# Will this change to a Trainium2 kernel pass its check?

The kernel runs 3 model parts in a row (internlm, longf, tinymoe) on the 8 cores of one Trainium2 chip. It is written with Tile and Bass and kept as a source tree under src/, which a build step joins into one file. The check builds it, runs it in the instruction-level simulator with the race detector on, and compares the outputs with a reference. The source before the change passes.

## The change

~~~diff
--- a/src/common/norms.py
+++ b/src/common/norms.py
@@ -10,17 +10,18 @@
     for n in range(parts):
         nc.vector.bn_stats(scratch[:, 6 * n : 6 * n + 6], z[:, n * size : (n + 1) * size])
     nc.vector.bn_aggr(out, scratch[:, : 6 * parts])
-def spread(nc, out, z, mean, root, shift):
-    nc.vector.scalar_tensor_tensor(shift, mean, -1.0, root, ALU.mult, ALU.mult)
-    nc.scalar.activation(out, z, FN.Identity, bias=shift, scale=root)
 def layer_norm(nc, out, z, gain, bias, eps, scratch, wide, half):
-    rows = z.shape[0]
+    rows, size = z.shape[0], z.shape[-1] // 2
     stats, mine, root, shift = (scratch[:rows, a:b] for a, b in ((0, 12), (12, 14), (14, 15), (15, 16)))
     row_stats(nc, mine, z, stats)
     inverse_root(nc, root, mine[:, 1:2], eps, half[:rows, :])
-    spread(nc, wide, z, mine[:, 0:1], root, shift)
-    nc.vector.tensor_tensor(wide, wide, gain, ALU.mult)
-    nc.vector.tensor_tensor(out, wide, bias, ALU.add)
+    nc.vector.scalar_tensor_tensor(shift, mine[:, 0:1], -1.0, root, ALU.mult, ALU.mult)
+    parts = [slice(n * size, (n + 1) * size) for n in range(2)]
+    for part in parts:
+        nc.scalar.activation(wide[:, part], z[:, part], FN.Identity, bias=shift, scale=root)
+    for part in parts:
+        nc.vector.tensor_tensor(wide[:, part], wide[:, part], gain[:, part], ALU.mult)
+        nc.vector.tensor_tensor(out[:, part], wide[:, part], bias[:, part], ALU.add)
 def layer_norm_pairs(nc, out, z, gain, bias, eps, scratch, wide, half):
     stats, mine, other, total = scratch[:, 0:6], scratch[:, 6:8], scratch[:, 8:10], scratch[:, 10:12]
     gap, square, var, root, mean, shift = (scratch[:, n : n + 1] for n in range(12, 18))
@@ -33,13 +34,14 @@
     nc.vector.scalar_tensor_tensor(var, total[:, 1:2], 0.5, square, ALU.mult, ALU.add)
     inverse_root(nc, root, var, eps, half)
     nc.vector.tensor_single_scalar(mean, total[:, 0:1], 0.5, ALU.mult)
-    spread(nc, wide, z, mean, root, shift)
+    nc.vector.scalar_tensor_tensor(shift, mean, -1.0, root, ALU.mult, ALU.mult)
+    nc.scalar.activation(wide, z, FN.Identity, bias=shift, scale=root)
     for h in range(2):
         rows, columns = slice(64 * h, 64 * h + 64), slice(z.shape[-1] * h, z.shape[-1] * (h + 1))
         nc.vector.tensor_tensor(wide[rows], wide[rows], gain[rows, columns], ALU.mult)
         nc.vector.tensor_tensor(out[rows], wide[rows], bias[rows, columns], ALU.add)
-def add_parts(nc, out, parts):
-    nc.vector.tensor_tensor(parts[:, 0:4, :], parts[:, 0:4, :], parts[:, 4:8, :], ALU.add)
-    nc.vector.tensor_tensor(parts[:, 0:2, :], parts[:, 0:2, :], parts[:, 2:4, :], ALU.add)
-    nc.vector.tensor_tensor(out, parts[:, 0, :], parts[:, 1, :], ALU.add)
+def add_parts(engine, out, parts):
+    engine.tensor_tensor(parts[:, 0:4, :], parts[:, 0:4, :], parts[:, 4:8, :], ALU.add)
+    engine.tensor_tensor(parts[:, 0:2, :], parts[:, 0:2, :], parts[:, 2:4, :], ALU.add)
+    engine.tensor_tensor(out, parts[:, 0, :], parts[:, 1, :], ALU.add)
 
--- a/src/longf/near.py
+++ b/src/longf/near.py
@@ -56,7 +56,7 @@
         copy(k.nc, engine, part[:], plan.near_down[:, columns])
         link.gather(parts[:], part[:], "R t c -> S t R c")
 def finish(k, plan):
-    for columns, parts in zip(COLUMNS, plan.near_parts):
-        add_parts(k.nc, plan.near_sum[:, columns], parts[:])
+    for columns, parts, engine in zip(COLUMNS, plan.near_parts, (k.nc.vector, k.nc.gpsimd)):
+        add_parts(engine, plan.near_sum[:, columns], parts[:])
     norm(k, plan, plan.near_y[:], plan.near_sum[:], "m")
 
--- a/src/longf/own.py
+++ b/src/longf/own.py
@@ -37,7 +37,7 @@
 def scatter_parts(link, plan):
     link.scatter(plan.parts[:], plan.part[:].rearrange("p r s t -> p r (s t)"), "R p S c -> S p R c")
 def finish(k, link, plan):
-    add_parts(k.nc, plan.total[:].rearrange("p s t -> p (s t)"), plan.parts[:])
+    add_parts(k.nc.vector, plan.total[:].rearrange("p s t -> p (s t)"), plan.parts[:])
     bank = k.lone.take("flip", [P, BLOCKS, P], BF16)
     for s in range(STEPS):
         h, b = divmod(s, BLOCKS)
--- a/src/longf/plan.py
+++ b/src/longf/plan.py
@@ -17,24 +17,25 @@
         self._near(k)
         self._own(k)
     def _attention(self, k):
-        s = k.area(WORK, WORK_END)
-        self.xT = s.ring("x2T", [P, STEPS, P], BF16, 2, "attn2")
+        s = k.area(EARLY, LATE)
+        self.weights = s.ring("weights2", [P, 3, P], BF16, 4, "attn2-crit2")
+        self.weightsT = s.ring("weights2T", [P, 3, P], BF16, 4, "attn2-crit2")
+        self.small = s.ring("small2", [P, 4, HEADS], F32, 4, "attn2-crit2")
         self.qkv = s.take("qkv2", [P, TILES, QKV], BF16, "attn2-crit2")
         self.qkT = s.take("qk2T", [P, 2, TOKENS], BF16, "attn2-crit2")
-        self.small = s.ring("small2", [P, 4, HEADS], F32, 4, "attn2-crit2")
+        s = k.area(WORK, WORK_END - 1760)
         self.mix = s.take("mix2", [P, TOKENS], BF16, "attn2-ffn2")
+        self.mix_all = s.take("mix2_all", [P, CORES, OWN], BF16, "attn2-ffn2")
+        self.near_wide = s.take("near_wide", [NEAR, WIDTH], BF16, "crit2")
+        self.weighted, self.flipped = {}, {}
+    def _near(self, k):
+        s = k.area(LATE, LATE + 12_288)
+        self.xT = s.ring("x2T", [P, STEPS, P], BF16, 2, "attn2")
         self.near_mix = s.take("near_mix", [P, NEAR], BF16, "attn2-crit2")
         self.near_mix_all = s.take("near_mix_all", [P, CORES, NEAR], BF16, "attn2-crit2")
-        self.mix_all = s.take("mix2_all", [P, CORES, OWN], BF16, "attn2-ffn2")
         self.near_mask = s.take("near_mask", [NEAR, NEAR_TILES * P], BF16, "attn2-crit2")
         self.picks = [s.take("pick", [P, NEAR], BF16, "attn2-crit2") for _ in range(2)]
         self.near_hidden = s.take("near_hidden", [P, HIDDEN_STEPS, NEAR], BF16, "crit2")
-        self.weighted, self.flipped = {}, {}
-    def _near(self, k):
-        s = k.area(EARLY, LATE)
-        self.weights = s.ring("weights2", [P, 3, P], BF16, 4, "attn2-crit2")
-        self.weightsT = s.ring("weights2T", [P, 3, P], BF16, 4, "attn2-crit2")
-        self.near_wide = s.take("near_wide", [NEAR, WIDTH], BF16, "crit2")
         self.near_mid = s.take("near_mid", [NEAR, WIDTH], BF16, "crit2")
         self.near_midT = s.take("near_midT", [P, STEPS, NEAR], BF16, "crit2")
         self.near_part = [s.take("near_part", [NEAR, width], BF16, "crit2") for width in NEAR_PARTS]
--- a/src/schedule.py
+++ b/src/schedule.py
@@ -44,7 +44,7 @@
         self.k.stream.load(loads, self.mark)
     def begin(self):
         self.load(loads1.first_loads(self.k, self.one))
-        self.connect([t[:] for t in self.one.mix_all + self.one.y_all], 2 * TILES1)
+        self.connect([t[:] for t in self.one.mix_all[:-1] + self.one.y_all[:-1]], 2 * (TILES1 - 1))
     def internlm(self):
         k, p = self.k, self.one
         return {
@@ -66,7 +66,8 @@
             tokens2.keep_rows(k, p, self.one, j)
             tokens2.flip_tokens(k, p, self.one, j)
         def near_links():
-            self.connect([t[:] for t in (p.near_mix_all, *p.near_parts)], 3, "near")
+            last = (self.one.mix_all[-1], self.one.y_all[-1])
+            self.connect([t[:] for t in (p.near_mix_all, *p.near_parts, *last)], 5, "near")
         def last_links():
             arrivals = (p.mix_all, p.midT_all, p.parts, self.three.parts, self.three.y_all)
             self.connect([t[:] for t in arrivals] + [p.y_rows[:, :]], 6, "last")
--- a/src/score.py
+++ b/src/score.py
@@ -4,19 +4,19 @@
 J20 T0 J21 K1 V0 J22 F3 S1 J23 R4 C
 J30 T1 J31 K2 V1 J32 F4 S2 J33
 J40 T2 J41 K3 V2 J42 S3 J43 y3 O1 T3
-K4 V3 g0 g1 g2 g3 S4 O2 O3 T4 V4 N
+K4 V3 O2 O0 S4 O3
 """
 CROSSING = """
-O0 X0 P0 H0 X1 P1 H1 O4 Q0 w0 y3
+X0 P0 H0 X1 P1 H1 Q0 N y2
 """
 LONGF = """
-X2 x1 U1@1 U2@1 U3@1 P2 H2 a0 n0 M B a1 a2 t0 v0 X3 P3 H3 y2
-n1 x2 E1@2 U4@2 U0@2 y4
-n2 n3 n4 w1 n5 t1 v1 w2 t2 v2 y2
-n6 Q1 w3 t3 v3 W o0
+X2 x1 U1@1 U2@1 U3@1 P2 H2 a0 n0 T4 a1 a2 V4 g0 g1
+n1 x2 E1@2 g2 g3 y2
+n2 n3 n4 n5 O4 B M w0 t0 v0 w1 X3 P3 H3 t1 v1
+n6 Q1 w2 x3 U4@3 U0@3 Y0@3 E2@3 w3 t2 v2 y4 t3 v3 W o0
 """
 TINYMOE = """
-m0 x3 Y0@3 E2@3 m1 L0 m2 A0 Y1 Y2 L1 D0 A1 E3 Y3 o1 L2 D1 A2 E4 Y4 o2 D2 L3 A3 D3
-u0 u1 u2 d0 d1 d2 d3 d4 d5 o3 L4 A4 D4 Z0 o4 Z1 Z2
+m0 m1 L0 m2 A0 Y1 Y2 L1 o1 D0 A1 E3 Y3 L2 o2 D1 A2 E4 Y4 D2
+u0 u1 u2 d0 d1 d2 d3 d4 d5 o3 L3 A3 D3 L4 A4 D4 Z0 o4 Z1 Z2
 """
 
--- a/src/tinymoe/plan.py
+++ b/src/tinymoe/plan.py
@@ -6,7 +6,7 @@
 PLACES = (
     (A, "attn1-moe", A + 2 * MATRIX, "attn1-moe"),
     (B, "load-moe", B + 2 * MATRIX, "load-moe"),
-    (C + MATRIX, "attn2-moe", C, "moe"),
+    (C + MATRIX, "ffn2-moe", C, "moe"),
     (A, "moe2", A + 2 * MATRIX, "moe2"),
     (B, "moe2", B + 2 * MATRIX, "moe2"),
 )
~~~

## Review

The diff moves attention tiles in src/longf/plan.py between the EARLY, LATE and WORK areas and shrinks the WORK area by 1760. This look asks which tiles with which scopes src/longf/plan.py takes from EARLY, LATE and WORK.

~~~text
$ cat -n src/longf/plan.py | sed -n '1,80p'
1	from src.common.arena import D, Ring
2	from src.common.memory import BIASES, EARLY, GATHERED, LATE, WEIGHTS2, WORK, WORK_END, X_OWN, Y_ALL
3	from src.common.types import BF16, CORES, F32, P
4	from src.longf.config import HALF, HEADS, HIDDEN_STEPS, NEAR, NEAR_PARTS, NEAR_TILES, NORMS, OWN, QKV, ROWS, STEPS, TILES, TOKENS, WIDTH
5	class Plan:
6	    def __init__(self, k):
7	        a = k.arena
8	        s = k.area(WEIGHTS2, X_OWN)
9	        self.w_qkv = s.take("w2_qkv", [P, STEPS, QKV], BF16, "load-attn2")
10	        self.w_o = s.take("w2_o", [P, STEPS, WIDTH], BF16, "load-ffn2")
11	        self.w_up = s.take("w2_up", [P, STEPS, HIDDEN_STEPS * P], BF16, "load-ffn2")
12	        self.w_down = s.take("w2_down", [P, HIDDEN_STEPS, WIDTH], BF16, "load-ffn2")
13	        s = k.area(BIASES, WORK)
14	        self.rows = s.take("rows", [ROWS, WIDTH], BF16, "load-ffn2")
15	        self.b_up = s.take("b_up", [HIDDEN_STEPS, P], BF16, "load-ffn2")
16	        self._attention(k)
17	        self._near(k)
18	        self._own(k)
19	    def _attention(self, k):
20	        s = k.area(WORK, WORK_END)
21	        self.xT = s.ring("x2T", [P, STEPS, P], BF16, 2, "attn2")
22	        self.qkv = s.take("qkv2", [P, TILES, QKV], BF16, "attn2-crit2")
23	        self.qkT = s.take("qk2T", [P, 2, TOKENS], BF16, "attn2-crit2")
24	        self.small = s.ring("small2", [P, 4, HEADS], F32, 4, "attn2-crit2")
25	        self.mix = s.take("mix2", [P, TOKENS], BF16, "attn2-ffn2")
26	        self.near_mix = s.take("near_mix", [P, NEAR], BF16, "attn2-crit2")
27	        self.near_mix_all = s.take("near_mix_all", [P, CORES, NEAR], BF16, "attn2-crit2")
28	        self.mix_all = s.take("mix2_all", [P, CORES, OWN], BF16, "attn2-ffn2")
29	        self.near_mask = s.take("near_mask", [NEAR, NEAR_TILES * P], BF16, "attn2-crit2")
30	        self.picks = [s.take("pick", [P, NEAR], BF16, "attn2-crit2") for _ in range(2)]
31	        self.near_hidden = s.take("near_hidden", [P, HIDDEN_STEPS, NEAR], BF16, "crit2")
32	        self.weighted, self.flipped = {}, {}
33	    def _near(self, k):
34	        s = k.area(EARLY, LATE)
35	        self.weights = s.ring("weights2", [P, 3, P], BF16, 4, "attn2-crit2")
36	        self.weightsT = s.ring("weights2T", [P, 3, P], BF16, 4, "attn2-crit2")
37	        self.near_wide = s.take("near_wide", [NEAR, WIDTH], BF16, "crit2")
38	        self.near_mid = s.take("near_mid", [NEAR, WIDTH], BF16, "crit2")
39	        self.near_midT = s.take("near_midT", [P, STEPS, NEAR], BF16, "crit2")
40	        self.near_part = [s.take("near_part", [NEAR, width], BF16, "crit2") for width in NEAR_PARTS]
41	        s = k.area(D + 1536, GATHERED)
42	        self.norms = s.take("norms", [P, len(NORMS), WIDTH], BF16, "attn2-ffn2")
43	        s = k.area(GATHERED, GATHERED + 12_288)
44	        self.near_parts = [s.take("near_parts", [NEAR, CORES, width], BF16, "attn2-crit2") for width in NEAR_PARTS]
45	        s = k.area(Y_ALL, Y_ALL + 4096)
46	        self.near_sum = s.take("near_sum", [NEAR, WIDTH], F32, "crit2")
47	        s = k.area(WORK_END - 1760, WORK_END)
48	        self.near_y = s.take("near_y", [NEAR, WIDTH], BF16, "crit2-out")
49	        self.scratch = s.ring("scratch2", [P, 24], F32, 2, "crit2-ffn2")
50	    def _own(self, k):
51	        s = k.area(Y_ALL + 12_288, BIASES)
52	        self.part = s.take("part2", [P, CORES, STEPS, OWN], BF16, "ffn2")
53	        self.mid = s.take("mid2", [P, HALF], BF16, "ffn2")
54	        self.midT = s.take("mid2T", [P, STEPS, OWN], BF16, "ffn2")
55	        s = k.area(X_OWN, Y_ALL)
56	        self.sum = s.take("sum2", [P, HALF], F32, "ffn2")
57	        self.total = s.take("total2", [P, STEPS, OWN], BF16, "ffn2")
58	        s = k.area(WEIGHTS2, WEIGHTS2 + 4608)
59	        self.hidden = s.take("hidden2", [P, HIDDEN_STEPS, TOKENS], BF16, "ffn2-out")
60	        self.wide = s.take("wide2", [P, HALF], BF16, "ffn2-out")
61	        self.y = s.take("y2", [P, HALF], BF16, "ffn2-out")
62	        s = k.area(GATHERED + 12_288, GATHERED + 20_480)
63	        self.midT_all = s.take("mid2T_all", [P, CORES, STEPS, OWN], BF16, "attn2-ffn2")
64	        self.x_own = s.take("x2_own", [P, HALF], BF16, "attn2-ffn2")
65	        self.biases = s.take("biases", [P, HIDDEN_STEPS + STEPS], BF16, "attn2-ffn2")
66	        self.eighth = s.take("b_down_eighth", [P, STEPS], F32, "attn2-ffn2")
67	        s = k.area(D + 28_672, D + 36_864)
68	        self.parts = s.take("parts2", [P, CORES, STEPS * OWN], BF16, "attn2-ffn2")
69	        self.x_rows = k.nc.dram_tensor("x2_rows", [TOKENS, WIDTH], BF16)
70	        self.y_rows = k.nc.dram_tensor("y2_rows", [TOKENS, WIDTH], BF16)
~~~

src/longf/plan.py lines 20-49 show the old placements by name, but not the addresses. The names come from src/common/memory.py, imported on line 2. What are the bounds of the EARLY, LATE, WORK, GATHERED and Y_ALL areas?

~~~text
$ cat -n src/common/memory.py | sed -n '1,60p'
1	from src.common.arena import C, D, END
2	from src.common.program import CONSTANTS_END
3	WEIGHTS2 = CONSTANTS_END
4	X_OWN = WEIGHTS2 + 23_040
5	Y_ALL = X_OWN + 2560
6	BIASES = Y_ALL + 5 * 4096
7	WORK = BIASES + 1792
8	WORK_END = END
9	EARLY = C
10	LATE = C + 12_288
11	GATHERED = D + 8192
~~~

The longf plan uses scope names such as attn2-crit2 on lines 9 to 68. This look asks which tiles in src take from an area or arena, and under which scope.

~~~text
$ grep -rnE '\.area\(|arena\.|def take|def ring|PHASES|"attn2|EARLY|LATE\b|"crit2' src
src/tinymoe/experts.py:28:    return [k.arena.psum("down3", [TOKENS, BANK_COLUMNS], F32, bank) for bank in (1, 6, 7)][: WIDTH // BANK_COLUMNS]
src/tinymoe/plan.py:9:    (C + MATRIX, "attn2-moe", C, "moe"),
src/tinymoe/plan.py:21:        s = k.area(Y_ALL, Y_ALL + 12_288)
src/tinymoe/plan.py:28:        s = k.area(WORK + 13_824, WORK_END - 1760)
src/tinymoe/plan.py:35:        s = k.area(Y_ALL - 256, Y_ALL)
src/tinymoe/plan.py:36:        self.gain = s.take("gain3", [P, STEPS // 2, 2], BF16, "attn2-moe2")
src/tinymoe/plan.py:37:        self.gates = s.take("gates", [TOKENS, EXPERTS], BF16, "attn2-moe2")
src/tinymoe/plan.py:38:        s = k.area(GATHERED, GATHERED + 12_288)
src/internlm/plan.py:24:        s = k.area(WORK, WORK_END)
src/common/arena.py:8:PHASES = ("load", "attn1", "proj1", "attn2", "crit2", "ffn2", "moe", "moe2", "out")
src/common/arena.py:21:        first, last = (PHASES.index(x) for x in (life.split("-") * 2)[:2])
src/common/arena.py:45:    def take(self, name, shape, dtype, life):
src/common/arena.py:46:        return self.arena.sbuf(name, shape, dtype, self._room(name, shape, dtype), life)
src/common/arena.py:47:    def ring(self, name, shape, dtype, count, life):
src/common/arena.py:52:    def take(self, name, shape, dtype):
src/common/arena.py:55:        return self.arena.psum(name, shape, dtype, bank)
src/common/arena.py:60:        arena.claim(name, at, self.size * count, life)
src/common/arena.py:61:    def take(self):
src/common/arena.py:64:        return self.arena.put(self.name, self.shape, self.dtype, at)
src/common/memory.py:9:EARLY = C
src/common/memory.py:10:LATE = C + 12_288
src/longf/plan.py:2:from src.common.memory import BIASES, EARLY, GATHERED, LATE, WEIGHTS2, WORK, WORK_END, X_OWN, Y_ALL
src/longf/plan.py:8:        s = k.area(WEIGHTS2, X_OWN)
src/longf/plan.py:13:        s = k.area(BIASES, WORK)
src/longf/plan.py:20:        s = k.area(WORK, WORK_END)
src/longf/plan.py:21:        self.xT = s.ring("x2T", [P, STEPS, P], BF16, 2, "attn2")
src/longf/plan.py:22:        self.qkv = s.take("qkv2", [P, TILES, QKV], BF16, "attn2-crit2")
src/longf/plan.py:23:        self.qkT = s.take("qk2T", [P, 2, TOKENS], BF16, "attn2-crit2")
src/longf/plan.py:24:        self.small = s.ring("small2", [P, 4, HEADS], F32, 4, "attn2-crit2")
src/longf/plan.py:25:        self.mix = s.take("mix2", [P, TOKENS], BF16, "attn2-ffn2")
src/longf/plan.py:26:        self.near_mix = s.take("near_mix", [P, NEAR], BF16, "attn2-crit2")
src/longf/plan.py:27:        self.near_mix_all = s.take("near_mix_all", [P, CORES, NEAR], BF16, "attn2-crit2")
src/longf/plan.py:28:        self.mix_all = s.take("mix2_all", [P, CORES, OWN], BF16, "attn2-ffn2")
src/longf/plan.py:29:        self.near_mask = s.take("near_mask", [NEAR, NEAR_TILES * P], BF16, "attn2-crit2")
src/longf/plan.py:30:        self.picks = [s.take("pick", [P, NEAR], BF16, "attn2-crit2") for _ in range(2)]
src/longf/plan.py:31:        self.near_hidden = s.take("near_hidden", [P, HIDDEN_STEPS, NEAR], BF16, "crit2")
src/longf/plan.py:34:        s = k.area(EARLY, LATE)
src/longf/plan.py:35:        self.weights = s.ring("weights2", [P, 3, P], BF16, 4, "attn2-crit2")
src/longf/plan.py:36:        self.weightsT = s.ring("weights2T", [P, 3, P], BF16, 4, "attn2-crit2")
src/longf/plan.py:37:        self.near_wide = s.take("near_wide", [NEAR, WIDTH], BF16, "crit2")
(62 lines in all)
~~~

The grep listed areas in src/tinymoe/plan.py, src/internlm/plan.py and src/longf/plan.py, and it pointed to src/common/arena.py for the life phases and the claim. src/common/memory.py lines 9-10 put EARLY at C and LATE at C + 12288. What are C, D, END, and does the arena refuse overlapping lives?

~~~text
$ cat -n src/common/arena.py | sed -n '1,68p'
1	from math import prod
2	from src.common.types import BYTES
3	SLOT = 36_864
4	A, B, C, D = (n * SLOT for n in range(4))
5	SMALL = 4 * SLOT
6	END = 212_800
7	BANK = 2048
8	PHASES = ("load", "attn1", "proj1", "attn2", "crit2", "ffn2", "moe", "moe2", "out")
9	def size_of(shape, dtype):
10	    return -(-prod(shape[1:]) * BYTES[dtype] // 32) * 32
11	class Arena:
12	    def __init__(self, tc, stack):
13	        self.pool = stack.enter_context(tc.sbuf_pool(name="arena", bufs=1))
14	        self.banks = stack.enter_context(tc.psum_pool(name="banks", bufs=1))
15	        self.spots = []
16	        self.count = 0
17	    def fresh(self, name):
18	        self.count += 1
19	        return f"{name}_{self.count}"
20	    def claim(self, name, at, size, life):
21	        first, last = (PHASES.index(x) for x in (life.split("-") * 2)[:2])
22	        assert at % 32 == 0 and at + size <= END, (name, at, size)
23	        for other, lo, hi, since, until in self.spots:
24	            clash = at < hi and lo < at + size and first <= until and since <= last
25	            assert not clash, f"{name} and {other} share bytes"
26	        self.spots.append((name, at, at + size, first, last))
27	    def put(self, name, shape, dtype, at):
28	        label = self.fresh(name)
29	        return self.pool.tile(list(shape), dtype, name=label, tag=label, offset=at)
30	    def sbuf(self, name, shape, dtype, at, life):
31	        self.claim(name, at, size_of(shape, dtype), life)
32	        return self.put(name, shape, dtype, at)
33	    def psum(self, name, shape, dtype, bank):
34	        assert bank + -(-prod(shape[1:]) * BYTES[dtype] // BANK) <= 8, name
35	        label = self.fresh(name)
36	        return self.banks.tile(list(shape), dtype, name=label, tag=label, offset=bank * BANK)
37	class Area:
38	    def __init__(self, arena, start, end):
39	        self.arena, self.at, self.end = arena, start, end
40	    def _room(self, name, shape, dtype, count=1):
41	        at = self.at
42	        self.at += size_of(shape, dtype) * count
43	        assert self.at <= self.end, f"{name} ends at {self.at}, past {self.end}"
44	        return at
45	    def take(self, name, shape, dtype, life):
46	        return self.arena.sbuf(name, shape, dtype, self._room(name, shape, dtype), life)
47	    def ring(self, name, shape, dtype, count, life):
48	        return Ring(self.arena, name, shape, dtype, self._room(name, shape, dtype, count), count, life)
49	class Banks:
50	    def __init__(self, arena, banks, width=1):
51	        self.arena, self.places, self.turn = arena, banks[::width], 0
52	    def take(self, name, shape, dtype):
53	        bank = self.places[self.turn % len(self.places)]
54	        self.turn += 1
55	        return self.arena.psum(name, shape, dtype, bank)
56	class Ring:
57	    def __init__(self, arena, name, shape, dtype, at, count, life):
58	        self.arena, self.name, self.shape, self.dtype, self.at, self.count, self.turn = arena, name, list(shape), dtype, at, count, 0
59	        self.size = size_of(shape, dtype)
60	        arena.claim(name, at, self.size * count, life)
61	    def take(self):
62	        at = self.at + self.size * (self.turn % self.count)
63	        self.turn += 1
64	        return self.arena.put(self.name, self.shape, self.dtype, at)
~~~

src/common/memory.py gave the area bases relative to C, D, END and CONSTANTS_END. The grep pointed to line 24 of src/internlm/plan.py for a tile area in WORK. Which internlm tiles occupy C and D, under what life, and is y_all or mix_all of the last tile among them?

~~~text
$ cat -n src/internlm/plan.py | sed -n '1,50p'
1	from src.common.arena import A, C, D, Ring
2	from src.common.memory import BIASES, GATHERED, WORK, WORK_END, X_OWN, Y_ALL
3	from src.common.types import BF16, CORES, F32, P
4	from src.internlm.config import CHUNKS, COLUMNS, HEAD, QUERIES, STEPS, TILES, TURNED, WEIGHTS, WIDTH
5	ORDER = (1, 2, 3, 4, 0)
6	class Plan:
7	    def __init__(self, k):
8	        a = k.arena
9	        tiles = range(TILES)
10	        self.x = [a.sbuf("x", [P, WIDTH], BF16, C + 4096 * i, "load-attn1") for i in tiles]
11	        size, at, self.w = STEPS // CHUNKS, C + 20_480, []
12	        for c in range(CHUNKS):
13	            self.w.append([])
14	            for name, width in WEIGHTS:
15	                self.w[c].append(a.sbuf(name, [P, size, width], BF16, at, "load-attn1"))
16	                at += size * width * 2
17	        self.xT = Ring(a, "xT", [P, STEPS, P], BF16, D, 2, "attn1")
18	        self.mix_all = [a.sbuf("mix_all", [P, CORES, QUERIES, P], BF16, GATHERED + 4096 * i, "load-proj1") for i in tiles]
19	        self.w_o = a.sbuf("w_o", [P, CORES, QUERIES, COLUMNS], BF16, D + 28_672, "load-proj1")
20	        self.y = Ring(a, "y", [P, COLUMNS], BF16, D, 3, "proj1-attn2")
21	        self.x_own = a.sbuf("x_own", [P, TILES, COLUMNS], BF16, X_OWN, "load-proj1")
22	        self.y_all = [a.sbuf("y_all", [P, CORES, COLUMNS], BF16, Y_ALL + 4096 * ORDER.index(i), "load-attn2") for i in tiles]
23	        self.junk = Ring(a, "junk", [P, WIDTH], BF16, A + 24_576, 1, "load")
24	        s = k.area(WORK, WORK_END)
25	        self.gain = s.take("gain", [P, STEPS], BF16, "load-attn1")
26	        self.cos = s.take("cos", [P, TILES, HEAD // 2], BF16, "load-attn1")
27	        self.sin = s.take("sin", [P, TILES, HEAD // 2], BF16, "load-attn1")
28	        self.root = s.take("root", [P, TILES], F32, "load-attn1")
29	        self.mean_square = s.take("mean_square", [P, TILES], F32, "load-attn1")
30	        self.raw = s.ring("raw", [P, TURNED, HEAD], BF16, 1, "attn1")
31	        self.qk = s.ring("qk", [P, TURNED, HEAD], BF16, 1, "attn1")
32	        self.part = s.ring("part", [P, 2, TURNED, HEAD], BF16, 1, "attn1")
33	        self.qkT = s.take("qkT", [P, TILES, TURNED, P], BF16, "attn1")
34	        self.v = s.take("v", [P, TILES, HEAD], BF16, "attn1")
35	        self.weights = s.ring("weights", [P, TILES, P], BF16, 2, "attn1")
36	        self.weightsT = s.ring("weightsT", [P, TILES, QUERIES, P], BF16, 1, "attn1")
37	        self.small = s.ring("small", [P, 4, QUERIES], F32, 4, "attn1")
38	        self.mix = s.ring("mix", [P, QUERIES, P], BF16, 3, "attn1")
39	        self.flipped, self.projected, self.heads, self.weighted = {}, {}, {}, {}
~~~

The grep pointed to src/tinymoe/plan.py lines 21, 28, 35 and 38 for areas beside Y_ALL, WORK and GATHERED. The diff changes line 9 from attn2-moe to ffn2-moe. What lies at C + MATRIX, and under which life?

~~~text
$ cat -n src/tinymoe/plan.py | sed -n '1,60p'
1	from src.common.arena import A, B, C, D
2	from src.common.memory import GATHERED, WORK, WORK_END, Y_ALL
3	from src.common.types import BF16, CORES, F32, P
4	from src.tinymoe.config import COLUMNS, EXPERTS, HIDDEN, HIDDEN_STEPS, SOURCE_WIDTH, STEPS, TOKENS, WIDTH
5	MATRIX = 12_288
6	PLACES = (
7	    (A, "attn1-moe", A + 2 * MATRIX, "attn1-moe"),
8	    (B, "load-moe", B + 2 * MATRIX, "load-moe"),
9	    (C + MATRIX, "attn2-moe", C, "moe"),
10	    (A, "moe2", A + 2 * MATRIX, "moe2"),
11	    (B, "moe2", B + 2 * MATRIX, "moe2"),
12	)
13	class Plan:
14	    def __init__(self, k):
15	        a = k.arena
16	        self.gate, self.up, self.down = [], [], []
17	        for lift, lift_life, lower, lower_life in PLACES:
18	            self.gate.append(a.sbuf("gate", [P, STEPS, HIDDEN], BF16, lift, lift_life))
19	            self.up.append(a.sbuf("up", [P, STEPS, HIDDEN], BF16, lift + MATRIX, lift_life))
20	            self.down.append(a.sbuf("down", [P, HIDDEN_STEPS, WIDTH], BF16, lower, lower_life))
21	        s = k.area(Y_ALL, Y_ALL + 12_288)
22	        self.hT = s.take("hT", [P, STEPS, TOKENS], BF16, "moe-moe2")
23	        self.root = s.take("root3", [P, TOKENS], F32, "moe-moe2")
24	        self.factor = s.take("factor", [P, EXPERTS, TOKENS], F32, "moe-moe2")
25	        self.gated = s.ring("gated", [P, HIDDEN_STEPS, TOKENS], F32, 2, "moe-moe2")
26	        self.lifted = s.ring("lifted", [P, HIDDEN_STEPS, TOKENS], F32, 2, "moe-moe2")
27	        self.hidden = s.ring("hidden3", [P, HIDDEN_STEPS, TOKENS], BF16, 2, "moe-moe2")
28	        s = k.area(WORK + 13_824, WORK_END - 1760)
29	        self.mean_square = s.take("mean_square3", [TOKENS, 1], F32, "moe")
30	        self.scale = s.take("scale3", [TOKENS, 1], F32, "moe")
31	        self.high = s.take("high", [TOKENS, 1], BF16, "moe")
32	        self.low = s.take("low", [TOKENS, 1], F32, "moe")
33	        self.scales = s.take("scales", [TOKENS, 2, TOKENS], BF16, "moe")
34	        self.junk = a.sbuf("junk3", [TOKENS, SOURCE_WIDTH], BF16, D, "moe")
35	        s = k.area(Y_ALL - 256, Y_ALL)
36	        self.gain = s.take("gain3", [P, STEPS // 2, 2], BF16, "attn2-moe2")
37	        self.gates = s.take("gates", [TOKENS, EXPERTS], BF16, "attn2-moe2")
38	        s = k.area(GATHERED, GATHERED + 12_288)
39	        self.parts = s.take("parts3", [TOKENS, CORES, COLUMNS], F32, "ffn2-out")
40	        self.y_all = s.take("y3_all", [TOKENS, CORES, COLUMNS], BF16, "ffn2-out")
41	        self.total = s.take("total3", [TOKENS, COLUMNS], BF16, "ffn2-out")
42	        self.part = a.sbuf("part3", [TOKENS, WIDTH], F32, C, "moe2-out")
~~~

The schedule hunk removes the last mix_all and y_all from the first connect and adds them to near_links. This look asks how connect counts, and what the words of src/score.py run.

~~~text
$ cat -n src/schedule.py | sed -n '1,80p'
1	import re
2	from contextlib import ExitStack
3	from src import score
4	from src.common.exchange import exchange
5	from src.common.pe import keep_warm
6	from src.common.program import Program
7	from src.common.types import F32, P
8	from src.internlm import attention as attention1
9	from src.internlm import loads as loads1
10	from src.internlm import output as output1
11	from src.internlm import qkv as qkv1
12	from src.internlm import tokens as tokens1
13	from src.internlm.config import STEPS as STEPS1
14	from src.internlm.config import TILES as TILES1
15	from src.internlm.plan import Plan as Plan1
16	from src.longf import attention as attention2
17	from src.longf import loads as loads2
18	from src.longf import near, own
19	from src.longf import qkv as qkv2
20	from src.longf import tokens as tokens2
21	from src.longf.plan import Plan as Plan2
22	from src.tinymoe import experts as experts3
23	from src.tinymoe import loads as loads3
24	from src.tinymoe import output as output3
25	from src.tinymoe import tokens as tokens3
26	from src.tinymoe.plan import Plan as Plan3
27	QUARTER = STEPS1 // 4
28	class Schedule:
29	    def __init__(self, k):
30	        self.k, self.core, self.pool_core = k, k.nc.sync.partition_id(), k.nc.gpsimd.partition_id()
31	        self.one, self.two, self.three = Plan1(k), Plan2(k), Plan3(k)
32	        self.links = ExitStack()
33	        self.link = self.mark = None
34	        self.steps = self.internlm() | self.longf() | self.tinymoe()
35	    def connect(self, outs, sends, stream=None):
36	        self.links.close()
37	        self.link = self.links.enter_context(exchange(self.k.tc, outs, sends, stream))
38	    def play(self, words):
39	        for word in words.split():
40	            name, numbers, mark = re.fullmatch(r"([A-Za-z])(\d*)(?:@(\d+))?", word).groups()
41	            self.mark = mark and int(mark)
42	            self.steps[name](*map(int, numbers))
43	    def load(self, loads):
44	        self.k.stream.load(loads, self.mark)
45	    def begin(self):
46	        self.load(loads1.first_loads(self.k, self.one))
47	        self.connect([t[:] for t in self.one.mix_all + self.one.y_all], 2 * TILES1)
48	    def internlm(self):
49	        k, p = self.k, self.one
50	        return {
51	            "I": lambda: self.load(loads1.output_loads(k, p)),
52	            "R": lambda i: tokens1.statistics(k, p, i, self.pool_core),
53	            "F": lambda i: tokens1.flip_tokens(k, p, i),
54	            "G": lambda c: tokens1.fold_gain(k, p, c),
55	            "J": lambda i, q: qkv1.project(k, p, i, range(q * QUARTER, (q + 1) * QUARTER)),
56	            "K": lambda i: qkv1.flip_heads(k, p, i),
57	            "S": lambda i: attention1.weigh(k, p, i),
58	            "T": lambda i: attention1.flip_weights(k, p, i),
59	            "V": lambda i: attention1.mix_values(k, self.link, p, i),
60	            "O": lambda i: output1.project_out(k, self.link, p, i),
61	            "U": lambda i: output1.store_output(k, p, i),
62	        }
63	    def longf(self):
64	        k, p = self.k, self.two
65	        def flip_tokens(j):
66	            tokens2.keep_rows(k, p, self.one, j)
67	            tokens2.flip_tokens(k, p, self.one, j)
68	        def near_links():
69	            self.connect([t[:] for t in (p.near_mix_all, *p.near_parts)], 3, "near")
70	        def last_links():
71	            arrivals = (p.mix_all, p.midT_all, p.parts, self.three.parts, self.three.y_all)
72	            self.connect([t[:] for t in arrivals] + [p.y_rows[:, :]], 6, "last")
73	        group = attention2.near_group()
74	        tile = attention2.tile_group
75	        near_steps = (
76	            lambda: near.begin_projection(k, p, self.one),
77	            lambda: near.end_projection(k, p),
78	            lambda: near.flip_mid(k, p),
79	            lambda: near.lift(k, p),
80	            lambda: near.begin_lower(k, p),
~~~

Lines 46-47 open 2 * TILES1 links at the start; lines 68-69 open three in near_links. Arena line 24 compares lives only as labels. Open hazards: late tile 4 links, and src/tinymoe/plan.py lines 35-37 lying on the end of internlm x_own. Which words run near_links, and what do x1-x3 do?

~~~text
$ cat -n src/schedule.py | sed -n '80,159p'
80	            lambda: near.begin_lower(k, p),
81	            lambda: near.lower(k, self.link, p),
82	            lambda: near.finish(k, p),
83	        )
84	        near_attention = (
85	            lambda: attention2.weigh(k, p, group),
86	            lambda: attention2.flip_weights(k, p, group),
87	            lambda: (attention2.mix_values(k, p, group, p.near_mix[:]), attention2.gather_near(self.link, p)),
88	        )
89	        own_steps = (
90	            lambda: attention2.scatter_own(self.link, p),
91	            lambda: own.project(k, p),
92	            lambda: own.gather_mid(k, self.link, p),
93	            lambda: own.scatter_parts(self.link, p),
94	            lambda: (own.finish(k, self.link, p), own.store_output(k, p)),
95	        )
96	        return {
97	            "x": lambda n: k.marks.mark(n),
98	            "C": lambda: k.consts.late(),
99	            "y": lambda n: keep_warm(k.nc, k.flips.take("warm", [P, 512], F32)[:], p.w_o[:, 0, 0:512], 2 * n),
100	            "N": lambda: near.constants(k, p),
101	            "g": lambda n: near.spread_norm(k, p, n),
102	            "X": flip_tokens,
103	            "P": lambda j: qkv2.project(k, p, j),
104	            "H": lambda j: qkv2.flip_heads(k, p, j),
105	            "Q": lambda n: (near_links, last_links)[n](),
106	            "q": lambda: self.load(loads2.head_loads(k, p, self.pool_core)),
107	            "b": lambda: self.load(loads2.bias_loads(k, p, self.core)),
108	            "r": lambda: self.load(loads2.row_loads(k, p)),
109	            "B": lambda: self.load(loads2.step_bias_loads(k, p)),
110	            "W": lambda: self.load(loads2.own_loads(k, p, self.core)),
111	            "w": lambda j: attention2.weigh(k, p, tile(j)),
112	            "t": lambda j: attention2.flip_weights(k, p, tile(j)),
113	            "v": lambda j: attention2.mix_values(k, p, tile(j), p.mix[:, j * 128 : (j + 1) * 128]),
114	            "a": lambda n: near_attention[n](),
115	            "n": lambda n: near_steps[n](),
116	            "o": lambda n: own_steps[n](),
117	            "u": lambda f: own.lift(k, p, f),
118	            "d": lambda s: own.lower(k, p, s),
119	        }
120	    def tinymoe(self):
121	        k, p = self.k, self.three
122	        rows = self.two.near_y[:]
123	        sums, hidden = {}, {}
124	        def lift(x):
125	            sums[x] = experts3.lift(k, p, x)
126	        def gate(x):
127	            hidden[x] = experts3.gate(k, p, x, sums[x])
128	        def lower(x):
129	            if x == 0:
130	                self.sums = experts3.output_banks(k)
131	            experts3.lower(k, p, x, hidden[x], self.sums)
132	        token_steps = (
133	            lambda: tokens3.flip_tokens(k, p, rows),
134	            lambda: tokens3.scales(k, p, rows),
135	            lambda: tokens3.factors(k, p),
136	        )
137	        last_steps = (
138	            lambda: (output3.partial(k, p, self.sums, rows), output3.scatter(self.link, p)),
139	            lambda: output3.gather(k, self.link, p),
140	            lambda: output3.store(k, p),
141	        )
142	        return {
143	            "M": lambda: self.load(loads3.small_loads(k, p)),
144	            "E": lambda x: self.load(loads3.lift_loads(k, p, x)),
145	            "Y": lambda x: self.load(loads3.lower_loads(k, p, x)),
146	            "m": lambda n: token_steps[n](),
147	            "L": lift,
148	            "A": gate,
149	            "D": lower,
150	            "Z": lambda n: last_steps[n](),
151	        }
152	def run(tc, ins, outs, stack):
153	    with tc.manual_schedule():
154	        s = Schedule(Program(tc, ins, outs, stack))
155	        s.begin()
156	        for words in (score.INTERNLM, score.CROSSING, score.LONGF, score.TINYMOE):
157	            s.play(words)
158	        s.links.close()
~~~

The printed lines map M to small_loads, B to step_bias_loads, W to own_loads, b to bias_loads and Q0 to near_links; x is k.marks.mark, not a load. The diff places O4 after n5 and before B and M. This look asks for the whole word order, and which lines in src use x_own, y_all, mix_all and the biases.

~~~text
$ grep -rnE '^([A-Za-z][0-9]*(@[0-9])? ){3}|x_own|\.y_all|\.mix_all|p(lan)?\.biases|\.eighth|plan\.gain|plan\.gates|\.norms\b|Banks\(|near_wide|near_parts' src
src/tinymoe/tokens.py:1:from src.common.norms import inverse_root, mean_square
src/tinymoe/tokens.py:10:        k.nc.vector.tensor_scalar_mul(plan.hT[:, n, :], bank[:, n % SOURCE_STEPS, :], plan.gain[:, n // 2, n % 2 : n % 2 + 1])
src/tinymoe/tokens.py:27:        chain(nc, factor[:, x, :], [(plan.gates[:, x : x + 1].to_broadcast([TOKENS, P]), scale) for scale in both])
src/tinymoe/output.py:17:    link.gather(plan.y_all[:], plan.total[:], "R t c -> S t R c")
src/tinymoe/output.py:19:    k.nc.sync.dma_start(out=k.outs[2][:, :], in_=plan.y_all[:].rearrange("t r c -> t (r c)"))
src/tinymoe/plan.py:40:        self.y_all = s.take("y3_all", [TOKENS, CORES, COLUMNS], BF16, "ffn2-out")
src/tinymoe/loads.py:5:    yield Load(plan.gates, plan.gates[:], k.ins["tinymoe_gates"][:, :])
src/tinymoe/loads.py:6:    yield Load(plan.gain, plan.gain[:], k.ins["tinymoe_g_m"][:].rearrange("(s p b) -> p s b", p=P, b=2), "gpsimd")
src/score.py:2:R0 F0 G0 R1 I G1 b r E0 J00 J01 F1 J02 J03 R2
src/score.py:3:q J10 J11 K0 J12 F2 S0 J13 R3
src/score.py:4:J20 T0 J21 K1 V0 J22 F3 S1 J23 R4 C
src/score.py:5:J30 T1 J31 K2 V1 J32 F4 S2 J33
src/score.py:6:J40 T2 J41 K3 V2 J42 S3 J43 y3 O1 T3
src/score.py:7:K4 V3 g0 g1 g2 g3 S4 O2 O3 T4 V4 N
src/score.py:10:O0 X0 P0 H0 X1 P1 H1 O4 Q0 w0 y3
src/score.py:13:X2 x1 U1@1 U2@1 U3@1 P2 H2 a0 n0 M B a1 a2 t0 v0 X3 P3 H3 y2
src/score.py:14:n1 x2 E1@2 U4@2 U0@2 y4
src/score.py:15:n2 n3 n4 w1 n5 t1 v1 w2 t2 v2 y2
src/score.py:16:n6 Q1 w3 t3 v3 W o0
src/score.py:19:m0 x3 Y0@3 E2@3 m1 L0 m2 A0 Y1 Y2 L1 D0 A1 E3 Y3 o1 L2 D1 A2 E4 Y4 o2 D2 L3 A3 D3
src/score.py:20:u0 u1 u2 d0 d1 d2 d3 d4 d5 o3 L4 A4 D4 Z0 o4 Z1 Z2
src/schedule.py:47:        self.connect([t[:] for t in self.one.mix_all + self.one.y_all], 2 * TILES1)
src/schedule.py:69:            self.connect([t[:] for t in (p.near_mix_all, *p.near_parts)], 3, "near")
src/schedule.py:71:            arrivals = (p.mix_all, p.midT_all, p.parts, self.three.parts, self.three.y_all)
src/internlm/tokens.py:3:from src.common.norms import inverse_root, mean_square
src/internlm/tokens.py:13:            k.nc.vector.tensor_scalar_mul(tile[:, n, :], tile[:, n, :], plan.gain[:, s : s + 1])
src/internlm/tokens.py:18:    k.nc.gpsimd.tensor_copy(plan.x_own[:, i, :], plan.x[i][:, bass.ds(core * COLUMNS, COLUMNS)])
src/internlm/output.py:7:    chain(k.nc, out[:], [(plan.mix_all[i][:, r, g, :], plan.w_o[:, r, g, :]) for r, g in heads])
src/internlm/output.py:9:    k.nc.vector.tensor_tensor(y[:], out[:], plan.x_own[:, i, :], ALU.add)
src/internlm/output.py:10:    link.gather(plan.y_all[i][:], y[:], "R t c -> S t R c")
src/internlm/output.py:13:    k.nc.sync.dma_start(out=rows, in_=plan.y_all[i][:].rearrange("t r c -> t (r c)"))
src/internlm/plan.py:18:        self.mix_all = [a.sbuf("mix_all", [P, CORES, QUERIES, P], BF16, GATHERED + 4096 * i, "load-proj1") for i in tiles]
src/internlm/plan.py:21:        self.x_own = a.sbuf("x_own", [P, TILES, COLUMNS], BF16, X_OWN, "load-proj1")
src/internlm/plan.py:22:        self.y_all = [a.sbuf("y_all", [P, CORES, COLUMNS], BF16, Y_ALL + 4096 * ORDER.index(i), "load-attn2") for i in tiles]
src/internlm/attention.py:34:    link.gather(plan.mix_all[i][:], mix[:], "R e g t -> S e R g t")
src/internlm/loads.py:13:    yield Load(plan.gain, plan.gain[:], k.ins["internlm_g_a"][:].rearrange("(p s) -> p s", s=STEPS), "scalar")
src/common/consts.py:15:        self.eighth = area.take("eighth", [P, P], BF16, "load-out")
src/common/consts.py:21:        nc.gpsimd.memset(self.eighth[:], 1.0 / CORES)
src/common/consts.py:22:        keep(nc, self.eighth[:], -1, ALU.is_equal, 0, 1, 0.0)
src/common/program.py:13:        self.flips = Banks(self.arena, [0, 1])
(76 lines in all)
~~~

In the word order, N, U and O4 move as the diff shows, and old g0-g3 preceded n0. The shown part of the use list ended before src/longf. The diff's src/longf/near.py holds near.constants and spread_norm. Does n0 or n1 read y_all tile 4 or norms 2 and 3 before they are written?

~~~text
$ cat -n src/longf/near.py | sed -n '1,65p'
1	from src.common.consts import MASKED, keep
2	from src.common.evac import copy
3	from src.common.norms import add_parts, layer_norm
4	from src.common.pe import chain, cut, flip
5	from src.common.types import ALU, BF16, F32, FN, P
6	from src.longf.config import EPS, HIDDEN_STEPS, NEAR, NEAR_PARTS, NORMS, ROW_DOWN, ROW_NORMS, ROW_O, ROWS, STEPS, WIDTH, WINDOW, WORKERS
7	from src.longf.tokens import rows_of
8	COLUMNS = (slice(0, NEAR_PARTS[0]), slice(NEAR_PARTS[0], WIDTH))
9	BANKS = [NEAR, 2 * NEAR_PARTS[0]]
10	def constants(k, plan):
11	    nc = k.nc
12	    for n, pick in enumerate(plan.picks):
13	        nc.gpsimd.memset(pick[:], 1.0)
14	        keep(nc, pick[:], -2, ALU.is_equal, n * P - 1, 1, 0.0)
15	    nc.gpsimd.memset(plan.near_mask[:], 0.0)
16	    keep(nc, plan.near_mask[:], 1, ALU.is_ge, WINDOW - 1, -2, MASKED)
17	    keep(nc, plan.near_mask[:], -1, ALU.is_ge, WINDOW + 1, 2, MASKED)
18	def wide_chain(k, out, pairs, start, stop, banks=COLUMNS):
19	    for columns in banks:
20	        chain(k.nc, out[:, columns], [(lhsT, rhs[:, columns]) for lhsT, rhs in pairs], start=start, stop=stop)
21	def begin_projection(k, plan, before):
22	    out = plan.near_out = k.near.take("near_out", BANKS, F32)
23	    bias = (k.consts.row(ROW_O, ROWS, NEAR), plan.rows[:])
24	    wide_chain(k, out, [bias, *((pick[:], rows_of(before, n)) for n, pick in enumerate(plan.picks))], True, False)
25	def spread_norm(k, plan, n):
26	    for columns, engine in zip(COLUMNS, ("act", "dve")):
27	        out = k.sums.take("spread", [P, columns.stop - columns.start], F32)
28	        chain(k.nc, out[:], [(k.consts.row(ROW_NORMS + n, ROWS, P), plan.rows[:, columns])])
29	        copy(k.nc, engine, plan.norms[:, n, columns], out[:])
30	def norm(k, plan, out, z, which):
31	    gain, bias = (plan.norms[:NEAR, NORMS.index(f"{x}_{which}"), :] for x in "gb")
32	    layer_norm(k.nc, out, z, gain, bias, EPS, plan.scratch.take(), plan.near_wide[:], k.consts.half[:])
33	def end_projection(k, plan):
34	    wide_chain(k, plan.near_out, [(plan.near_mix_all[:, r, :], plan.w_o[:, r, :]) for r in range(WORKERS)], False, True)
35	    norm(k, plan, plan.near_mid[:], plan.near_out[:, 0:WIDTH], "a")
36	def flip_mid(k, plan):
37	    bank = k.flips.take("flip", [P, STEPS, NEAR], BF16)
38	    flip(k.nc, bank, cut(plan.near_mid[:]), k.consts.ident)
39	    copy(k.nc, "dve", plan.near_midT[:], bank[:])
40	def lift(k, plan):
41	    bank = k.sums.take("near_hidden", [P, HIDDEN_STEPS, NEAR], F32)
42	    ones = k.consts.ident[0:HIDDEN_STEPS, 0:HIDDEN_STEPS].unsqueeze(2).to_broadcast([HIDDEN_STEPS, HIDDEN_STEPS, NEAR])
43	    k.nc.tensor.matmul(bank[:], lhsT=plan.b_up[:], rhs=ones, start=True, stop=False)
44	    for f in range(HIDDEN_STEPS):
45	        pairs = [(plan.w_up[:, s, f * P : (f + 1) * P], plan.near_midT[:, s, :]) for s in range(STEPS)]
46	        chain(k.nc, bank[:, f, :], pairs, start=False, stop=f == HIDDEN_STEPS - 1)
47	    k.nc.scalar.activation(plan.near_hidden[:], bank[:], FN.Gelu_apprx_tanh)
48	def begin_lower(k, plan):
49	    out = plan.near_down = k.near.take("near_down", BANKS, F32)
50	    bias = (k.consts.row(ROW_DOWN, ROWS, NEAR, k.consts.eighth), plan.rows[:])
51	    wide_chain(k, out, [bias, (k.consts.eighth[:NEAR, :NEAR], plan.near_mid[:])], True, False)
52	def lower(k, link, plan):
53	    pairs = [(plan.near_hidden[:, f, :], plan.w_down[:, f, :]) for f in range(HIDDEN_STEPS)]
54	    for columns, part, parts, engine in zip(COLUMNS, plan.near_part, plan.near_parts, ("act", "dve")):
55	        wide_chain(k, plan.near_down, pairs, False, True, [columns])
56	        copy(k.nc, engine, part[:], plan.near_down[:, columns])
57	        link.gather(parts[:], part[:], "R t c -> S t R c")
58	def finish(k, plan):
59	    for columns, parts in zip(COLUMNS, plan.near_parts):
60	        add_parts(k.nc, plan.near_sum[:, columns], parts[:])
61	    norm(k, plan, plan.near_y[:], plan.near_sum[:], "m")
~~~

near.py line 24 reads rows_of(before, n) in n0, now before O4. Lines 31 and 35 need only norms named g_a and b_a in n1, now before g2 and g3. The order of NORMS, the tiles behind rows_of, who writes x_own, and the PSUM banks of k.near remain open: what are they?

~~~text
$ grep -rnE 'NORMS =|\bFIRST\b|def rows_of|before|\b(p|plan)\.(biases|eighth|b_up|rows)\b.*(Load|eighth)|Load\(plan\.(biases|x_own|rows|b_up|eighth)|self\.[a-z]+ = Banks|^(NEAR|TOKENS|NEAR_PARTS|WIDTH|OWN|HALF|QKV|ROWS)\b.* =|plan\.(x_own|eighth)\b|\bTILES =|k\.(work|wide|near|scores|lone|sums|mixes)\.take' src
src/tinymoe/tokens.py:22:    root = k.sums.take("root", [P, TOKENS], F32)
src/tinymoe/tokens.py:25:    factor = k.sums.take("factor", [P, EXPERTS, TOKENS], F32)
src/tinymoe/config.py:1:TOKENS = 96
src/tinymoe/config.py:2:WIDTH = 1536
src/internlm/tokens.py:7:HALF = STEPS // 2
src/internlm/tokens.py:18:    k.nc.gpsimd.tensor_copy(plan.x_own[:, i, :], plan.x[i][:, bass.ds(core * COLUMNS, COLUMNS)])
src/internlm/config.py:1:TOKENS = 640
src/internlm/config.py:2:WIDTH = 2048
src/internlm/config.py:3:TILES = TOKENS // 128
src/internlm/config.py:10:QKV = (QUERIES + 2) * HEAD
src/internlm/output.py:9:    k.nc.vector.tensor_tensor(y[:], out[:], plan.x_own[:, i, :], ALU.add)
src/internlm/attention.py:30:    out = k.mixes.take("mix", [HEAD, QUERIES, P], F32)
src/common/program.py:13:        self.flips = Banks(self.arena, [0, 1])
src/common/program.py:14:        self.pairs = Banks(self.arena, [2, 3])
src/common/program.py:15:        self.wide = Banks(self.arena, [2, 3, 4, 5], width=2)
src/common/program.py:16:        self.turns = Banks(self.arena, [5, 4])
src/common/program.py:17:        self.mixes = Banks(self.arena, [5])
src/common/program.py:18:        self.heads = Banks(self.arena, [6])
src/common/program.py:19:        self.outputs = Banks(self.arena, [7])
src/common/program.py:20:        self.near = Banks(self.arena, [2, 3], width=2)
src/common/program.py:21:        self.scores = Banks(self.arena, [4, 5])
src/common/program.py:22:        self.sums = Banks(self.arena, [6, 7])
src/common/program.py:23:        self.lifts = Banks(self.arena, [2, 3, 4, 5])
src/common/program.py:24:        self.lone = Banks(self.arena, [0])
src/longf/tokens.py:5:def rows_of(before, j):
src/longf/tokens.py:6:    return before.y_all[FIRST_TILE + j][:, 0:SOURCE_CORES, :].rearrange("t r c -> t (r c)")
src/longf/tokens.py:7:def keep_rows(k, plan, before, j):
src/longf/tokens.py:8:    k.nc.sync.dma_start(out=plan.x_rows[j * P : (j + 1) * P, :], in_=rows_of(before, j))
src/longf/tokens.py:9:def flip_tokens(k, plan, before, j):
src/longf/tokens.py:12:    flip(k.nc, bank, cut(rows_of(before, j)), k.consts.ident)
src/longf/config.py:1:TOKENS = 512
src/longf/config.py:2:WIDTH = 768
src/longf/config.py:3:TILES = TOKENS // 128
src/longf/config.py:8:QKV = 3 * HEADS * HEAD
src/longf/config.py:11:OWN = TOKENS // 8
src/longf/config.py:12:HALF = WIDTH // 2
src/longf/config.py:18:NEAR = 96
src/longf/config.py:20:NEAR_PARTS = (512, 256)
src/longf/config.py:21:NORMS = ("g_a", "b_a", "g_m", "b_m")
src/longf/config.py:22:ROW_QKV, ROW_O, ROW_DOWN, ROW_NORMS = 0, 1, 2, 3
(60 lines in all)
~~~

NORMS is g_a, b_a, g_m, b_m, so n1 needs g0 and g1 alone. near_out spans banks 2 and 3 from n0 to n1, and T4, a1, a2, V4 now run between. Who writes banks 2 and 3 there, and how does exchange count 5 sends on one stream? The value of FIRST_TILE was not shown.

~~~text
$ grep -rnE 'k\.(pairs|turns|wide|lifts|flips)\.take|FIRST_TILE =|[^.]\bouts\b|\bsends\b|\bcredits?\b|[sS]emaphore|wait_ge|\bstream\b.*(if|=)|def (exchange|gather|scatter|flip_weights|mix_values|__enter__|__exit__|close|send)|remote' src
src/tinymoe/tokens.py:7:    bank = k.flips.take("flip", [P, SOURCE_STEPS, TOKENS], BF16)
src/tinymoe/experts.py:7:        bank = k.lifts.take("lift", [P, HIDDEN_STEPS, TOKENS], F32)
src/tinymoe/output.py:12:def scatter(link, plan):
src/tinymoe/output.py:14:def gather(k, link, plan):
src/main.py:9:def tile_stack_internlm_longf_tinymoe_kernel(tc, ins, outs):
src/main.py:11:        run(tc, ins, outs, stack)
src/schedule.py:35:    def connect(self, outs, sends, stream=None):
src/schedule.py:37:        self.link = self.links.enter_context(exchange(self.k.tc, outs, sends, stream))
src/schedule.py:99:            "y": lambda n: keep_warm(k.nc, k.flips.take("warm", [P, 512], F32)[:], p.w_o[:, 0, 0:512], 2 * n),
src/schedule.py:152:def run(tc, ins, outs, stack):
src/schedule.py:154:        s = Schedule(Program(tc, ins, outs, stack))
src/internlm/tokens.py:23:        bank = k.flips.take("flip", [P, HALF, P], BF16)
src/internlm/attention.py:21:def flip_weights(k, plan, i):
src/internlm/attention.py:25:        bank = k.turns.take("turn", [P, count, P], BF16)
src/internlm/attention.py:29:def mix_values(k, link, plan, i):
src/internlm/qkv.py:35:    bank = k.flips.take("flip", [P, TURNED, P], BF16)
src/common/stream.py:13:        self.hard = cycle([tc.alloc_semaphore(f"stream_{n}") for n in range(ring)])
src/common/stream.py:14:        self.soft = cycle([tc.alloc_semaphore(f"soft_{n}") for n in range(soft)])
src/common/exchange.py:9:        got = self.handle.remote_dma_broadcast_einops(out, src, remote_sem=sem, **pattern)
src/common/exchange.py:11:    def gather(self, out, src, pattern, **sizes):
src/common/exchange.py:13:    def scatter(self, out, src, pattern, **sizes):
src/common/exchange.py:16:def exchange(tc, outs, sends, stream=None):
src/common/exchange.py:17:    with tc.collective(replica_groups=CHIP, shared_outs=outs, sems=sends, stream=stream) as handle:
src/common/program.py:7:    def __init__(self, tc, ins, outs, stack):
src/common/program.py:8:        self.tc, self.nc, self.ins, self.outs = tc, tc.nc, ins, outs
src/common/program.py:12:        self.stream = Stream(tc, self.marks)
src/longf/tokens.py:11:    bank = k.flips.take("flip", [P, STEPS, P], BF16)
src/longf/config.py:16:FIRST_TILE = 1
src/longf/near.py:37:    bank = k.flips.take("flip", [P, STEPS, NEAR], BF16)
src/longf/own.py:12:    out = k.lifts.take("out2", [P, HALF], F32)
src/longf/own.py:20:def gather_mid(k, link, plan):
src/longf/own.py:26:    bank = k.lifts.take("hidden2", [P, TOKENS], F32)
src/longf/own.py:30:    bank = k.lifts.take("down2", [P, TOKENS], F32)
src/longf/own.py:37:def scatter_parts(link, plan):
src/longf/attention.py:37:def flip_weights(k, plan, group):
src/longf/attention.py:40:        bank = k.flips.take("flip", [P, len(group.keys), group.count], BF16)
src/longf/attention.py:46:def mix_values(k, plan, group, out):
src/longf/attention.py:54:def gather_near(link, plan):
src/longf/attention.py:56:def scatter_own(link, plan):
src/longf/qkv.py:12:    bank = k.flips.take("flip", [P, 2, P], BF16)
~~~

T4 takes turns (banks 5 and 4), V4 takes mixes (bank 5) and near_out holds banks 2 and 3; FIRST_TILE is 1, so n0 reads y_all tiles 1 and 2. The 5 sends are counted below; the library behind tc.collective was not read. Does the changed kernel pass the check?

## Verdict

1. The change delays T4, V4 and O4 into LONGF, moves attention tiles to C, splits layer_norm and gives one near sum to gpsimd.
2. Sends: the first exchange has 2 * (5 - 1) = 8, for V0-V3 and O0-O3. The near exchange has 5: a2, V4, two in n5 (near.py:54-57), O4. Q1 follows O4.
3. x_own tile 4 spans Y_ALL - 512 to Y_ALL; gain3 starts at Y_ALL - 256 and gates lies right after it. O4 reads it at output.py:9, and M now follows O4; it preceded nothing of O4 before either, since O4 stood in CROSSING.
4. mix_all tile 4 spans GATHERED + 16384 to + 20480 and shares bytes with midT_all, x2_own and biases. B, W and Q1 follow O4. Ordering of these overlapping tiles by Tile is likely, not read.
5. Values: FIRST_TILE is 1, so n0 reads y_all tiles 1 and 2, and X3 reads tile 4 after O4. n1 needs g_a and b_a, which g0 and g1 write before it.
6. PSUM: near_out holds banks 2 and 3; T4 takes 5 and 4, V4 takes 5, g takes 6 and 7.
7. SBUF: near_wide and mix2 are written after V4. The E2 place at C + 12288 waits for mark 3, after n6 and P3.
8. Left open: the collective's handshake, the gpsimd queue and the stream's waits. The heaviest risk, step 4, comes out ordered by the words.

Forecast: passes.

## The check

~~~text
tile_stack_internlm_longf_tinymoe.py: 36 modules, 1149 lines
Relative error of output 0 in the simulator: 3.731e-03
Relative error of output 1 in the simulator: 7.224e-03
Relative error of output 2 in the simulator: 8.281e-03
1 passed
~~~

## What the pass rests on

The changed kernel passed, with relative errors up to 8.281e-03. The verdict named step 4 as its heaviest risk; step 3 has O4 before M, where gates and gain3 share bytes with x_own tile 4. How Tile treats such overlap was not read. Where does lib describe slots, releases and manual order?

~~~text
$ grep -rnE 'waiting for tile slot|manual_schedule|overlapping|tile slot|released? (when|after|once)|last use' lib/concourse
(library or docs, not printed)
~~~

Do the docs say what happens when a tile at a fixed offset is written while an older tile on the same bytes has a later reader?

~~~text
$ grep -rnE 'offset=|manual_schedule|tile slot|release' docs
(library or docs, not printed)
~~~

The docs grep pointed to docs/trainium-docs/programming-models/02-tile.md lines 48-65: in SBUF and PSUM, the first write of a tile placed by offset waits for the last use of tiles written earlier on the same bytes. What happens there when a tile on those bytes was written earlier but is read again after a newer tile's write?

~~~text
$ cat -n docs/trainium-docs/programming-models/02-tile.md | sed -n '46,68p'
(library or docs, not printed)
~~~

Does src/score.py hold the line with O4, B and M in the form that the diff gives?

~~~text
$ cat -n src/score.py | sed -n '1,22p'
1	INTERNLM = """
2	R0 F0 G0 R1 I G1 b r E0 J00 J01 F1 J02 J03 R2
3	q J10 J11 K0 J12 F2 S0 J13 R3
4	J20 T0 J21 K1 V0 J22 F3 S1 J23 R4 C
5	J30 T1 J31 K2 V1 J32 F4 S2 J33
6	J40 T2 J41 K3 V2 J42 S3 J43 y3 O1 T3
7	K4 V3 O2 O0 S4 O3
8	"""
9	CROSSING = """
10	X0 P0 H0 X1 P1 H1 Q0 N y2
11	"""
12	LONGF = """
13	X2 x1 U1@1 U2@1 U3@1 P2 H2 a0 n0 T4 a1 a2 V4 g0 g1
14	n1 x2 E1@2 g2 g3 y2
15	n2 n3 n4 n5 O4 B M w0 t0 v0 w1 X3 P3 H3 t1 v1
16	n6 Q1 w2 x3 U4@3 U0@3 Y0@3 E2@3 w3 t2 v2 y4 t3 v3 W o0
17	"""
18	TINYMOE = """
19	m0 m1 L0 m2 A0 Y1 Y2 L1 o1 D0 A1 E3 Y3 L2 o2 D1 A2 E4 Y4 D2
20	u0 u1 u2 d0 d1 d2 d3 d4 d5 o3 L3 A3 D3 L4 A4 D4 Z0 o4 Z1 Z2
21	"""
~~~

Line 15 of src/score.py holds O4 B M. The page says that in SBUF and PSUM, the first write of a tile placed by offset waits for the last use of tiles written earlier on the same bytes. Does exchange.py name the engine that issues gathers, as gpsimd issues the gain load?

~~~text
$ cat -n src/common/exchange.py | sed -n '1,22p'
1	from contextlib import contextmanager
2	from src.common.types import CHIP
3	class Exchange:
4	    def __init__(self, handle):
5	        self.handle, self.used = handle, 0
6	    def _send(self, out, src, **pattern):
7	        sem = self.handle.sems[self.used]
8	        self.used += 1
9	        got = self.handle.remote_dma_broadcast_einops(out, src, remote_sem=sem, **pattern)
10	        self.handle.wait_inc(sem, got, acquire=[out])
11	    def gather(self, out, src, pattern, **sizes):
12	        self._send(out, src, repeat=pattern, sizes=sizes)
13	    def scatter(self, out, src, pattern, **sizes):
14	        self._send(out, src, rearrange=pattern, sizes=sizes)
15	@contextmanager
16	def exchange(tc, outs, sends, stream=None):
17	    with tc.collective(replica_groups=CHIP, shared_outs=outs, sems=sends, stream=stream) as handle:
18	        yield Exchange(handle)
~~~

The engine of the gathers is not named in exchange.py; gpsimd is likely. The gain load is on gpsimd, and gain3 and gates lie on the last 256 bytes of x_own. Does moving M between n0 and T4, before V4 and O4, stop the build on a cycle?

M behind O4 guards the last 256 bytes of x_own, at Y_ALL - 256, which gates and gain3 share. The first write of each waits for the last use of x_own, the addition at src/internlm/output.py line 9 in O4. With M between n0 and T4, the gain load on gpsimd holds back the gathers of a2 and V4, which are likely issued there too. O4 needs mix_all tile 4 from the gather of V4, so the load, the gather and the addition should wait on one another at the build.

~~~diff
--- a/src/score.py
+++ b/src/score.py
@@ -10,9 +10,9 @@
 X0 P0 H0 X1 P1 H1 Q0 N y2
 """
 LONGF = """
-X2 x1 U1@1 U2@1 U3@1 P2 H2 a0 n0 T4 a1 a2 V4 g0 g1
+X2 x1 U1@1 U2@1 U3@1 P2 H2 a0 n0 M T4 a1 a2 V4 g0 g1
 n1 x2 E1@2 g2 g3 y2
-n2 n3 n4 n5 O4 B M w0 t0 v0 w1 X3 P3 H3 t1 v1
+n2 n3 n4 n5 O4 B w0 t0 v0 w1 X3 P3 H3 t1 v1
 n6 Q1 w2 x3 U4@3 U0@3 Y0@3 E2@3 w3 t2 v2 y4 t3 v3 W o0
 """
 TINYMOE = """
~~~

A deadlock at the build is likely: Tile's scheduler should stop with gates or gain3 waiting for a tile slot held by x_own.

~~~text
tile_stack_internlm_longf_tinymoe.py: 36 modules, 1149 lines
E   concourse.bass_interp.DeadlockException: Deadlock detected!
E   Tile gain3_100_214 (needed by I-2570, InstRemoteWaitInc from src/common/stream.py:19) is waiting for a slot of tag 'gain3_100' (without tag= or offset=, a tile's tag is its name) of pool 'arena' (bufs=1); live tiles on the bytes of that tag's free slots: x_own_24_138.
E   Tile gates_101_215 (needed by I-2565, InstRemoteWaitInc from src/common/stream.py:19) is waiting for a slot of tag 'gates_101' (without tag= or offset=, a tile's tag is its name) of pool 'arena' (bufs=1); live tiles on the bytes of that tag's free slots: x_own_24_138.
E   If tiles on the same bytes must be live at the same time, give one of them other bytes, for example with offset= or a larger ring window.
Core 0 deadlocked waiting for tile slot gain3_100_214 (space=SB, bytes=4096, tag=Some("gain3_100_arena_97")) in I-2570
Core 0 deadlocked waiting for tile slot gates_101_215 (space=SB, bytes=4096, tag=Some("gates_101_arena_97")) in I-2565
(cores stuck: [0]; every core's waits and its program are in check.log)
1 failed
~~~

## Why

In src/score.py the changed kernel places M, which loads gain3 and gates, behind O4. Both tiles lie in the last 256 bytes before Y_ALL, which x_own also covers, and src/internlm/output.py line 9 reads x_own in O4. The changed kernel passed. With M moved between n0 and T4, ahead of V4 and O4, the build stopped in Tile's scheduler: gain3 and gates waited for slots while x_own was live on their bytes. The runs do not isolate what held back O4; that the gather of V4 stood behind the gain load on gpsimd remains likely. The failed build tests neither the moved attention tiles nor the five sends of the near exchange. In these runs M after O4 held, as it did before the change, and M ahead of V4 and O4 failed.

Read before the verdict: src/longf/plan.py:1-80, src/common/memory.py:1-60, src/common/arena.py:1-68, src/internlm/plan.py:1-50, src/tinymoe/plan.py:1-60, src/schedule.py:1-80, src/schedule.py:80-159, src/longf/near.py:1-65.
